# Will this change to a Trainium2 kernel pass its check?

The kernel runs 3 model parts in a row (ditl, santa, persimmon) on the 8 cores of one Trainium2 chip. It is written with Tile and Bass and kept as a source tree under src/, which a build step joins into one file. The check builds it, runs it in the instruction-level simulator with the race detector on, and compares the outputs with a reference. The source before the change passes.

## The change

~~~diff
--- a/src/ditl/layer.py
+++ b/src/ditl/layer.py
@@ -37,7 +37,6 @@
         env.stream.hold()
         weights.k(env, (1,))
         weights.v(env)
-        weights.mod(env, 1)
         mod.columns(env, m, 0, 1)
         ln.scale_first(env, m, turned)
         consts.build_sums(env)
@@ -52,9 +51,8 @@
                     exchange.scatter(cc, 2, dst[rows, h], own[rows], "R p S t -> S p R t", wait=last, acquire=dst[:])
         qkv.values(env, m)
         exchange.scatter(cc, 3, m.v[:, :, :, 0:64], m.vo[:].rearrange("p s (h f) -> p s h f", h=2), "R p S h f -> S p R h f", acquire=m.v[:])
-        mod.compute(env, m, 1, 1)
-        exchange.gather(cc, 4, m.z1[:], m.part1[:], "R i f -> S R (i f)")
         env.stream.hold()
+        weights.mod(env, 1)
         weights.out(env)
         weights.up(env, range(0, 8))
         mod.load_gates(env, m)
@@ -62,10 +60,11 @@
         attention.run(env, m)
         for g, mix in enumerate((m.mix0, m.mix1)):
             exchange.scatter(cc, 5, m.mixes[:, :, g, :], mix[:], "R p (S i) -> S p R i", wait=g == 1, acquire=m.mixes[:])
-        warm.up(env, 6, 7)
+        mod.compute(env, m, 1, 1)
+        exchange.gather(cc, 4, m.z1[:], m.part1[:], "R i f -> S R (i f)")
+        warm.up(env, 14, 7)
         mod.columns(env, m, 1, 1)
         mod.gate(env, m, 0, 0)
-        warm.up(env, 4, 7)
 def feed_forward_half(env, load_next):
     m = env.ditl
     out.run(env, m)
~~~

## Review

The diff moves weights.mod(env, 1) behind a stream hold and moves mod.compute and exchange.gather after attention.run in src/ditl/layer.py. This read asks what surrounds these calls in that file and which names and calls stand between the old and new places.

~~~text
$ cat -n src/ditl/layer.py | sed -n '1,80p'
1	from src.common import columns, consts, exchange, tokens, warm
2	from src.common.types import ACT, ALL
3	from src.ditl import attention, ffn, ln, mod, out, plan, qkv, weights
4	from src.santa import weights as santa_weights
5	def start(env):
6	    nc, m = env.nc, env.ditl
7	    nc.scalar.preload_act_table(ACT.Tanh)
8	    weights.mod(env, 0)
9	    mod.load(env, m)
10	    for i, (p, n, rows) in enumerate(tokens.own_rows(env.ins["ditl_x"], env.pid)):
11	        (nc.sync, nc.scalar)[i % 2].dma_start(out=m.x[p : p + n, :], in_=rows)
12	    weights.q(env)
13	    weights.k(env, (0,))
14	def vectors(env):
15	    pack = columns.Pack(env.ditl.rows)
16	    for name in ("b_mod", "b_q", "b_k", "b_up"):
17	        pack.load(env.nc.gpsimd, name, env.ins["ditl_" + name])
18	    qkv.load(env, env.ditl)
19	    return pack
20	def attention_half(env):
21	    nc, tc = env.nc, env.tc
22	    m = env.ditl = env.arena.table("a", plan.TABLE)
23	    nc.vector.memset(m.v[:], 1.0)
24	    landing = [m.z0[:], m.z1[:], m.q[0:64, 0], m.q[64:128, 1], m.k[0:64, 0], m.k[64:128, 1], m.v[:, :, :, 0:64], m.mixes[:]]
25	    with tc.collective(replica_groups=ALL, shared_outs=landing, sems=6) as cc:
26	        start(env)
27	        c = consts.build(env)
28	        pack = vectors(env)
29	        mod.silu(env, m)
30	        mod.compute(env, m, 0, 1)
31	        exchange.gather(cc, 0, m.z0[:], m.part0[:], "R i f -> S R (i f)")
32	        turned = ln.first(env, m)
33	        consts.build_rest(env)
34	        pack.turn(nc, env.arena.bank(7), c.ident)
35	        pack.out(nc, m.bmod[:], "b_mod", "b_up")
36	        qkv.prepare(env, m)
37	        env.stream.hold()
38	        weights.k(env, (1,))
39	        weights.v(env)
40	        weights.mod(env, 1)
41	        mod.columns(env, m, 0, 1)
42	        ln.scale_first(env, m, turned)
43	        consts.build_sums(env)
44	        warm.up(env, 5, 7)
45	        for i, (name, own, dst) in enumerate((("q", m.qo, m.q), ("k", m.ko, m.k))):
46	            qkv.turned(env, m, name, own, 48 + 8 * i, i)
47	            for h in range(2):
48	                rows, last = slice(64 * h, 64 * h + 64), h == 1
49	                if i == 0:
50	                    exchange.scatter(cc, 1, dst[rows, h], own[rows].rearrange("p s (g i) -> p s g i", g=2), "R p S g i -> S p g R i", wait=last, acquire=dst[:])
51	                else:
52	                    exchange.scatter(cc, 2, dst[rows, h], own[rows], "R p S t -> S p R t", wait=last, acquire=dst[:])
53	        qkv.values(env, m)
54	        exchange.scatter(cc, 3, m.v[:, :, :, 0:64], m.vo[:].rearrange("p s (h f) -> p s h f", h=2), "R p S h f -> S p R h f", acquire=m.v[:])
55	        mod.compute(env, m, 1, 1)
56	        exchange.gather(cc, 4, m.z1[:], m.part1[:], "R i f -> S R (i f)")
57	        env.stream.hold()
58	        weights.out(env)
59	        weights.up(env, range(0, 8))
60	        mod.load_gates(env, m)
61	        warm.up(env, 8, 7)
62	        attention.run(env, m)
63	        for g, mix in enumerate((m.mix0, m.mix1)):
64	            exchange.scatter(cc, 5, m.mixes[:, :, g, :], mix[:], "R p (S i) -> S p R i", wait=g == 1, acquire=m.mixes[:])
65	        warm.up(env, 6, 7)
66	        mod.columns(env, m, 1, 1)
67	        mod.gate(env, m, 0, 0)
68	        warm.up(env, 4, 7)
69	def feed_forward_half(env, load_next):
70	    m = env.ditl
71	    out.run(env, m)
72	    mod.gate(env, m, 1, 0)
73	    warm.up(env, 5, 7)
74	    out.norm_second(env, m)
75	    env.stream.hold()
76	    santa_weights.projections(env)
77	    weights.down(env, range(0, 2))
78	    load_next(env)
79	    ffn.up(env, m)
80	    weights.down(env, range(2, 8))
~~~

Lines 40, 55 and 56 of src/ditl/layer.py are the old places; out.run at line 71, mod.gate at lines 67 and 72 and mod.load_gates at line 60 touch the mod data. From weights.mod, weights.out and weights.up, this read asks how each weight tile is loaded, under which stream slots and in which order.

~~~text
$ cat -n src/ditl/weights.py | sed -n '1,60p'
1	from src.common.weights import tiled
2	def mod(env, part):
3	    cols = (slice(0, 2048), slice(2048, 6144))[part]
4	    env.stream.load(f"a_mod{part}", [128, cols.stop - cols.start], lambda t: [(t[:], env.ins["ditl_w_mod"][:, cols])], slot=part)
5	def rows(env, name, slots, js=None):
6	    for j in js if js is not None else range(len(slots)):
7	        env.stream.load(f"a_{name}{j}", [128, 4, 1024], lambda t, j=j: [(t[:], tiled(env.ins[f"ditl_w_{name}"], 4 * j, 4))], slot=slots[j])
8	def q(env, js=None):
9	    rows(env, "q", (2, 3), js)
10	def k(env, js=None):
11	    rows(env, "k", (4, 5), js)
12	def v(env):
13	    rows(env, "v", (6, 7))
14	def out(env):
15	    rows(env, "o", (8, 9))
16	def up(env, js):
17	    for j in js:
18	        part = (512 * j, 512 * j + 512)
19	        env.stream.load(f"a_up{j}", [128, 8, 512], lambda t, part=part: [(t[:], tiled(env.ins["ditl_w_up"], 0, 8, part))], slot=(10, 11, 0, 1, 2, 3, 4, 5)[j])
20	def down(env, js):
21	    rows(env, "down", (6, 7, 10, 11, 0, 1, 2, 3), js)
~~~

The loads name fixed slots: line 4 gives mod part 1 slot 1, and line 19 gives a_up3 slot 1 as well, loaded by line 59 of src/ditl/layer.py, now ahead of the read in mod.compute. From env.stream.load and hold, this read of src/common/stream.py asks what happens when a slot is loaded again before use.

~~~text
$ cat -n src/common/stream.py | sed -n '1,60p'
1	from src.common.types import BF16, KB
2	SLOT = 8 * KB
3	SLOTS = 12
4	RING = 104 * KB
5	CACHE = 80 * KB
6	class Stream:
7	    def __init__(self, env):
8	        self.env, self.loads = env, {}
9	        self.sems = [env.tc.alloc_semaphore(f"slot{i}") for i in range(SLOTS + 3)]
10	        self.gate, self.held, self.opened, self.passed = env.tc.alloc_semaphore("gate"), 0, 0, 0
11	        self.paused = env.tc.alloc_semaphore("paused")
12	    def hold(self):
13	        self.held += 1
14	    def pause(self):
15	        self.held += 1
16	        self.passed = self.held
17	        with self.env.tc.tile_critical(name="pause", done={(self.paused, 1): []}):
18	            self.env.nc.sync.wait_ge(self.gate, self.held)
19	            self.env.nc.sync.nop().then_inc(self.paused, 1)
20	    def go(self, engine):
21	        self.opened += 1
22	        engine.nop().then_inc(self.gate, 1)
23	    def load(self, name, shape, srcs, slot):
24	        at = RING + slot * SLOT if slot < SLOTS else CACHE + (slot - SLOTS) * SLOT
25	        t = self.env.arena.place(f"w_{name}", shape, BF16, at)
26	        parts, done, sem = srcs(t), {}, self.sems[slot]
27	        with self.env.tc.tile_critical(name=f"load_{name}", done=done):
28	            if self.passed < self.held:
29	                self.passed = self.held
30	                self.env.nc.sync.wait_ge(self.gate, self.held)
31	            for view, src in parts:
32	                self.env.nc.sync.dma_start(out=view, in_=src).then_inc(sem, 16)
33	            done[(sem, 16 * len(parts))] = [t[:]]
34	        self.loads[name] = t
35	        return t
36	    def get(self, name):
37	        return self.loads[name]
~~~

Lines 24-25 place a load in slots 0 to 11 at RING plus slot times SLOT, and the one wait written in load is on gate, at line 30, if a hold has not been passed; whether the second placement evicts the first is left to env.arena.place. This grep over src asks where place is defined and where place, go, hold, pause and get are called, so the gate count and the overlap rule can be followed.

~~~text
$ grep -rnE 'def place|\.place\(|stream\.(go|hold|pause|get)\(|class Arena|evict|release' src
src/ditl/layer.py:37:        env.stream.hold()
src/ditl/layer.py:57:        env.stream.hold()
src/ditl/layer.py:75:    env.stream.hold()
src/ditl/mod.py:18:    nc, c, n, w = env.nc, env.consts, TILES[part], env.stream.get(f"a_mod{part}")
src/ditl/mod.py:37:            env.stream.go(nc.tensor)
src/ditl/attention.py:15:                env.stream.go(nc.tensor)
src/ditl/ffn.py:11:            ps, w = a.bank(4 + j % 4), env.stream.get(f"a_up{j}")
src/ditl/ffn.py:32:            w = env.stream.get(f"a_down{k // 4}")
src/ditl/qkv.py:14:    ws = [env.stream.get(f"a_{name}{j}") for j in range(2)]
src/ditl/qkv.py:37:    ws = [env.stream.get(f"a_v{j}") for j in range(2)]
src/ditl/out.py:15:    ws = [env.stream.get(f"a_o{j}") for j in range(2)]
src/ditl/out.py:24:                env.stream.go(nc.tensor)
src/common/arena.py:4:class Arena:
src/common/arena.py:12:    def place(self, name, shape, dtype, at):
src/common/arena.py:21:            setattr(out, name, self.place(f"{layer}_{name}", shape, dtype, at))
src/common/stream.py:25:        t = self.env.arena.place(f"w_{name}", shape, BF16, at)
src/santa/layer.py:27:        env.stream.hold()
src/santa/layer.py:32:        env.stream.hold()
src/santa/layer.py:65:    stream.hold()
src/santa/layer.py:71:            stream.pause()
src/santa/layer.py:77:            stream.pause()
src/santa/layer.py:88:        stream.pause()
src/santa/layer.py:93:        stream.pause()
src/santa/layer.py:98:        stream.pause()
src/santa/layer.py:100:        stream.pause()
src/santa/layer.py:105:        stream.pause()
src/santa/layer.py:109:        stream.pause()
src/santa/layer.py:115:        stream.pause()
src/santa/layer.py:121:        stream.pause()
src/santa/fold.py:14:    nc, wkv, wq = env.nc, env.stream.get("b_kv"), env.stream.get("b_q")
src/santa/fold.py:28:    nc, wkv, wq, ps = env.nc, env.stream.get("b_kv"), env.stream.get("b_q"), env.arena.bank(6)
src/santa/ffn.py:7:    ws = [env.stream.get(f"b_up{j}") for j in range(4)]
src/santa/ffn.py:20:                env.stream.go(nc.tensor)
src/santa/ffn.py:25:        env.stream.go(nc.tensor)
src/santa/ffn.py:31:    ws = [env.stream.get(f"b_down{j}") for j in range(4)]
src/santa/ffn.py:42:        env.stream.go(nc.tensor)
src/santa/qkv.py:31:                            env.stream.go(nc.tensor)
src/santa/out.py:10:    ws = [env.stream.get(f"b_o{j}") for j in range(8)]
src/santa/out.py:18:                    env.stream.go(nc.tensor)
src/persimmon/proj.py:6:    ws = [env.stream.get(f"c_w{n}") for n in "qkv"]
(47 lines in all)
~~~

The grep showed place at src/common/arena.py line 12, and go in src/ditl/mod.py line 37 and src/ditl/attention.py line 15, among other places. This read of src/common/arena.py asks how placement over an address already held by a live tile is treated.

~~~text
$ cat -n src/common/arena.py | sed -n '1,50p'
1	from src.common.types import F32, KB, P
2	SLAB = 207 * KB
3	BANK = 512
4	class Arena:
5	    def __init__(self, nc, stack):
6	        self.nc = nc
7	        self.base = -(-nc.sbuf_base // 32) * 32
8	        self.slab = stack.enter_context(nc.sbuf_tensor("slab", [P, SLAB // 4], F32))
9	        assert nc.sbuf_base == self.base + SLAB
10	        pairs = [nc.alloc_psum_tensor(f"pair{i}", [P, 2, BANK], F32) for i in range(2)]
11	        self.psum = [pairs[0], pairs[0], pairs[1], pairs[1], *(nc.alloc_psum_tensor(f"bank{i}", [P, 1, BANK], F32) for i in range(4, 8))]
12	    def place(self, name, shape, dtype, at):
13	        size = 4 if dtype == F32 else 2
14	        for d in shape[1:]:
15	            size *= d
16	        assert at % 32 == 0 and at + size <= SLAB, (name, at, size)
17	        return self.nc.alloc_sbuf_tensor_at(name, list(shape), dtype, offset=self.base + at)
18	    def table(self, layer, rows):
19	        out = Table()
20	        for name, (shape, dtype, at) in rows.items():
21	            setattr(out, name, self.place(f"{layer}_{name}", shape, dtype, at))
22	        return out
23	    def bank(self, i, n=1):
24	        return self.psum[i][:, :, :] if n == 2 else self.psum[i][:, i % 2 if i < 4 else 0, :]
25	    def banks(self, *which):
26	        return list({id(self.psum[i]): self.psum[i] for i in which}.values())
27	class Table:
28	    pass
~~~

The grep also showed that src/ditl/mod.py holds the stream.get of a_mod{part} at line 18 and a go on tensor at line 37. This read asks under which condition that go fires, what mod.compute reads and writes, and which banks and columns it uses.

~~~text
$ cat -n src/ditl/mod.py | sed -n '1,75p'
1	from src.common.section import section
2	from src.common.types import ACT, ADD, MUL
3	from src.ditl import config as cfg
4	TILES = (16, 32)
5	def load(env, m):
6	    env.nc.scalar.dma_start(out=m.cond[:], in_=env.ins["ditl_cond"][:, :])
7	def load_gates(env, m):
8	    for g, first in enumerate((cfg.GATE1, cfg.GATE2)):
9	        env.nc.sync.dma_start(out=m.bgate[:, g, :], in_=env.ins["ditl_b_mod"][first : first + 1024].unsqueeze(0))
10	def silu(env, m):
11	    nc, c, ps = env.nc, env.consts, env.arena.bank(1)[:, 0:1]
12	    nc.scalar.activation(m.th[:], m.cond[:], ACT.Tanh, scale=0.5)
13	    nc.vector.tensor_scalar(out=m.th[:], in0=m.th[:], scalar1=1.0, scalar2=0.5, op0=ADD, op1=MUL)
14	    nc.vector.tensor_tensor(out=m.srow[:], in0=m.th[:], in1=m.cond[:], op=MUL)
15	    nc.tensor.matmul(ps, m.srow[:], c.ones[0:1, 0:1], start=True, stop=True)
16	    nc.vector.tensor_copy(m.sc[:], ps)
17	def compute(env, m, part, which):
18	    nc, c, n, w = env.nc, env.consts, TILES[part], env.stream.get(f"a_mod{part}")
19	    ps, t, rows = env.arena.bank(0), env.arena.bank(1), (m.part0, m.part1)[part]
20	    with section(env, f"a_mod{part}", which) as s:
21	        for i in range(n):
22	            last = nc.tensor.matmul(ps[:, i : i + 1], w[:, i * 128 : (i + 1) * 128], m.sc[:], start=True, stop=True)
23	        nc.vector.wait_ge(s.pe.sem, s.pe.up(last))
24	        nc.tensor.wait_ge(s.dve.sem, s.dve.up(nc.vector.tensor_copy(m.own[:, 0:n], ps[:, 0:n])))
25	        k = s.pe.up(nc.tensor.transpose(t[0:n, 0:128], m.own[:, 0:n], c.ident32[:]))
26	        nc.vector.wait_ge(s.pe.sem, k)
27	        s.dve.up(nc.vector.tensor_copy(rows[:], t[0:n, 0:128]))
28	        s.free(s.pe, w, m.sc, m.own, c.ident32, *env.arena.banks(0))
29	        s.free(s.dve, m.own, rows, *env.arena.banks(0))
30	def columns(env, m, part, which):
31	    nc, c, n, z = env.nc, env.consts, TILES[part], (m.z0, m.z1)[part]
32	    ps, first = env.arena.bank(0), 16 * part
33	    with section(env, f"a_columns{part}", which) as s:
34	        for i in range(n):
35	            last = nc.tensor.matmul(ps[:, i : i + 1], z[:, i * 128 : (i + 1) * 128], c.ones[0:8, 0:1], start=True, stop=True)
36	        if part == 0:
37	            env.stream.go(nc.tensor)
38	        nc.vector.wait_ge(s.pe.sem, s.pe.up(last))
39	        k = s.dve.up(nc.vector.tensor_tensor(out=m.cols[:, first : first + n], in0=ps[:, 0:n], in1=m.bmod[:, first : first + n], op=ADD))
40	        nc.vector.wait_ge(s.dve.sem, k)
41	        scale = m.cols[:, (cfg.C_SCALE1, cfg.C_SCALE2)[part] :][:, 0:8]
42	        s.dve.up(nc.vector.tensor_scalar_add(scale, scale, 1.0))
43	        s.free(s.pe, z, c.ones, *env.arena.banks(0))
44	        s.free(s.dve, m.cols, m.bmod, *env.arena.banks(0))
45	def gate(env, m, g, which):
46	    nc, c, a, first = env.nc, env.consts, env.arena, (cfg.GATE1, cfg.GATE2)[g] - 2048
47	    out = (m.gate0, m.gate1)[g]
48	    with section(env, f"a_gate{g}", which) as s:
49	        for half in range(2):
50	            bank, cols = a.bank(4 + half), slice(first + half * 512, first + half * 512 + 512)
51	            nc.tensor.matmul(bank, c.ones[0:8, :], m.z1[:, cols], start=True, stop=False)
52	            n = s.pe.up(nc.tensor.matmul(bank, c.ones[0:1, :], m.bgate[:, g, half * 512 : (half + 1) * 512], start=False, stop=True))
53	            nc.scalar.wait_ge(s.pe.sem, n)
54	            s.act.up(nc.scalar.copy(out[:, half * 512 : (half + 1) * 512], bank))
55	        s.free(s.pe, m.z1, m.bgate, c.ones, *a.banks(4, 5))
56	        s.free(s.act, out, *a.banks(4, 5))
~~~

Arena.place only sets an address, so a_mod1 and a_up3 share the 8 KB of slot 1; compute reads w at src/ditl/mod.py line 22, and line 37's go runs for part 0 alone. This grep over lib/concourse asks where overlapping fixed allocations, overwritten reads and tile_critical are treated.

~~~text
$ grep -rnE 'def tile_critical|overlap|another tensor|uninit|unwritten|stale|alloc_sbuf_tensor_at|clobber|owner' lib/concourse
(library or docs, not printed)
~~~

src/ditl/mod.py line 20 wraps compute in section, and line 28 hands w to s.free, which may decide when slot 1 may be overwritten. This read of src/common/section.py asks what a section declares to Tile about the tiles it reads.

~~~text
$ cat -n src/common/section.py | sed -n '1,50p'
1	from contextlib import contextmanager
2	ENGINES = ("pe", "act", "dve", "pool", "sp")
3	class Count:
4	    def __init__(self, sem):
5	        self.sem, self.n = sem, 0
6	    def up(self, inst, by=1):
7	        inst.then_inc(self.sem, by)
8	        self.n += by
9	        return self.n
10	class Section:
11	    def __init__(self, sems, done):
12	        self.done = done
13	        for name, sem in zip(ENGINES, sems):
14	            setattr(self, name, Count(sem))
15	    def free(self, count, *tensors, at=None):
16	        self.done.setdefault((count.sem, count.n if at is None else at), []).extend(t[:] for t in tensors)
17	@contextmanager
18	def section(env, name, which=0):
19	    done = {}
20	    s = Section(env.sems[which], done)
21	    with env.tc.tile_critical(name=name, done=done):
22	        yield s
23	        for e in ENGINES:
24	            c = getattr(s, e)
25	            if c.n:
26	                done.setdefault((c.sem, c.n), [])
~~~

The lib grep listed tile_critical at lib/concourse/tile_rust.pyi line 849, and section.py line 16 records views of w for the done table; neither decides the overlapping placement. This grep over docs asks how Tile treats tensors that share bytes and reads of overwritten ones.

~~~text
$ grep -rnE 'overlap|same address|same bytes|alloc_sbuf_tensor_at|another tensor|no longer|bad read' docs
(library or docs, not printed)
~~~

The grep in lib pointed to tile_critical in lib/concourse/tile_rust.pyi at line 849, the call that both load and section use. This read asks how the done table and automatic dependencies order one critical block after another on shared memory.

~~~text
$ cat -n lib/concourse/tile_rust.pyi | sed -n '849,925p'
(library or docs, not printed)
~~~

docs/trainium-docs/programming-models/02-tile.md line 154 says that tensors which alloc_sbuf_tensor_at puts on shared bytes under different names count as aliases, and that outside section bodies and at their edges Tile orders accesses to them as if they overlapped within one tensor; the stub gave only the signature. Hazards: slot 1 overwritten before compute; sc, own or part1 sharing bytes with attention; the gate. This read of src/ditl/plan.py, imported at layer.py line 3, asks where the table tiles lie.

~~~text
$ cat -n src/ditl/plan.py | sed -n '1,60p'
1	from src.common.types import BF16, F32, KB
2	A = 4 * KB
3	TABLE = {
4	    "x": ([128, 1024], BF16, A),
5	    "x1": ([128, 1024], F32, A + 2 * KB),
6	    "xn": ([128, 1024], BF16, A + 6 * KB),
7	    "work": ([128, 64], F32, A + 8 * KB),
8	    "own": ([128, 32], F32, A + 8 * KB + 256),
9	    "cond": ([1, 128], BF16, A + 40 * KB),
10	    "th": ([1, 128], F32, A + 41 * KB),
11	    "srow": ([1, 128], BF16, A + 42 * KB),
12	    "sc": ([128, 1], BF16, A + 8 * KB + 448),
13	    "cols": ([128, 48], F32, A + 8 * KB + 480),
14	    "bmod": ([128, 96], F32, A + 8 * KB + 672),
15	    "rows": ([96, 128], BF16, A + 9 * KB + 32),
16	    "part0": ([16, 128], BF16, A + 9 * KB + 288),
17	    "part1": ([32, 128], BF16, A + 9 * KB + 544),
18	    "y": ([128, 1024], BF16, A + 10 * KB),
19	    "pt": ([128, 2, 8, 512], BF16, A + 12 * KB),
20	    "hid": ([128, 32, 128], BF16, A + 28 * KB),
21	    "h": ([128, 8, 128], BF16, A + 28 * KB),
22	    "qo": ([128, 8, 128], BF16, A + 30 * KB),
23	    "ko": ([128, 8, 128], BF16, A + 32 * KB),
24	    "vo": ([128, 8, 128], BF16, A + 34 * KB),
25	    "brow": ([128, 1024], BF16, A + 76 * KB),
26	    "q": ([128, 2, 2, 8, 64], BF16, A + 44 * KB),
27	    "k": ([128, 2, 8, 128], BF16, A + 48 * KB),
28	    "v": ([128, 8, 2, 65], BF16, A + 52 * KB),
29	    "mw": ([128, 4, 128], BF16, A + 54 * KB + 256),
30	    "mixq": ([128, 8, 128], BF16, A + 55 * KB + 256),
31	    "rec": ([128, 4, 4], F32, A + 57 * KB + 256),
32	    "mix0": ([128, 512], BF16, A + 58 * KB),
33	    "mix1": ([128, 512], BF16, A + 59 * KB),
34	    "mixes": ([128, 8, 2, 64], BF16, A + 60 * KB),
35	    "h2": ([128, 8, 128], BF16, A + 62 * KB),
36	    "gate0": ([128, 1024], F32, A + 68 * KB),
37	    "gate1": ([128, 1024], F32, A + 72 * KB),
38	    "tmp": ([128, 1024], F32, A + 80 * KB),
39	    "z0": ([8, 2048], BF16, A + 84 * KB),
40	    "z1": ([8, 4096], BF16, A + 88 * KB),
41	    "bgate": ([1, 2, 1024], BF16, A + 96 * KB),
42	}
~~~

The remaining gate hazard is whether attention opens the second hold before the moved mod.compute needs a_mod1. From the go at line 15 found by the grep, this read of src/ditl/attention.py asks when it fires, what attention reads before it, and which banks and tiles it uses.

~~~text
$ cat -n src/ditl/attention.py | sed -n '1,65p'
1	from src.ditl.pipeline import Pipeline, Unit
2	from src.common.section import section
3	from src.common.types import AX, BF16, MUL
4	from src.ditl import config as cfg
5	def unit(env, m, g, h):
6	    nc, c, index = env.nc, env.consts, 2 * g + h
7	    lo, free = 64 * h, 64 - 64 * h
8	    queries = m.q[:, h, g].rearrange("p r i -> p (r i)")
9	    keys = m.k[:, h].rearrange("p r t -> p (r t)")
10	    def score(i):
11	        def f(pair, b):
12	            q = queries[:, i * 128 : (i + 1) * 128]
13	            last = nc.tensor.matmul(pair[:, b, :], q, keys[:, b * 512 : (b + 1) * 512], start=True, stop=True)
14	            if index + i + b == 0:
15	                env.stream.go(nc.tensor)
16	            return last
17	        return f
18	    def maxima(i):
19	        return lambda pair: (pair.rearrange("p b f -> p (b f)"), m.mw[:, index, free + i : free + i + 1])
20	    def key(j):
21	        def f(bank):
22	            last = nc.tensor.matmul(bank, keys[:, j * 128 : (j + 1) * 128], queries, start=True, stop=True)
23	            return last, bank, m.pt[:, index % 2, j, :]
24	        return f
25	    def turn(t):
26	        return nc.tensor.transpose(t, m.mw[:, index, :], c.ident[:])
27	    def shift(t):
28	        out = queries[free : free + 64].rearrange("p (b f) -> p b f", b=4)
29	        src = t[free : free + 64].unsqueeze(1).broadcast_to([64, 4, 128])
30	        return nc.vector.tensor_tensor(out=out, in0=src, in1=c.blocks[free : free + 64], op=MUL)
31	    def weigh(j, bank):
32	        for i in range(4):
33	            last = nc.tensor.matmul(bank[:, 65 * i : 65 * i + 65], m.pt[:, index % 2, j, i * 128 : (i + 1) * 128], m.v[:, j, h, :],
34	                                    start=j == 0 and i == 0, stop=j == 7, skip_group_check=True)
35	        return last
36	    def norm(s, bank):
37	        out = bank[:, 0:260].rearrange("p (t f) -> p t f", t=4)
38	        rec = m.rec[:, index, :]
39	        n = s.dve.up(nc.vector.reciprocal(rec, out[:, :, 64]))
40	        nc.vector.wait_ge(s.dve.sem, n)
41	        s.dve.up(nc.vector.tensor_tensor(out=m.mixq[:, 4 * g : 4 * g + 4, lo : lo + 64], in0=out[:, :, 0:64],
42	                                         in1=rec.unsqueeze(2).broadcast_to([128, 4, 64]), op=MUL))
43	    def after(s, bank, n):
44	        t, mix = bank.bitcast(BF16)[:, 0:512], (m.mix0, m.mix1)[g]
45	        nc.tensor.wait_ge(s.dve.sem, n)
46	        for i in range(4):
47	            last = nc.tensor.transpose(t[:, i * 128 : (i + 1) * 128], m.mixq[:, 4 * g + i, :], c.ident[:])
48	        nc.scalar.wait_ge(s.pe.sem, s.pe.up(last))
49	        s.act.up(nc.scalar.copy(mix[:], t))
50	        s.free(s.act, mix)
51	    return Unit([score(i) for i in range(4)], [maxima(i) for i in range(4)], turn, shift, [key(j) for j in range(8)], weigh, norm, after if h else None)
52	def run(env, m):
53	    c = env.consts
54	    with section(env, "a_attention") as s:
55	        Pipeline(env, s, cfg.SCALE).run([unit(env, m, g, h) for g in range(2) for h in range(2)])
56	        s.free(s.pe, m.q, m.k, m.v, m.pt, m.mw, m.mixq, c.ident, *env.arena.banks(*range(8)))
57	        s.free(s.dve, m.q, m.mw, m.rec, m.mixq, c.blocks, *env.arena.banks(*range(8)))
58	        s.free(s.act, m.pt, *env.arena.banks(*range(8)))
~~~

Attention opens the gate at attention.py line 15 with a nop on tensor behind the first score matmul, which reads q and k; plan.py puts own, sc and part1 clear of pt, which starts at A + 12 KB. The slot 1 reuse decides, and nothing read closes it. Exchange bodies were not opened, so gather order stays open. Does the changed kernel fail as a bad read?

## Verdict

1. The change places the load of a_mod1 after the second hold, and mod.compute and gather 4 after attention and its scatters.
2. Slot 1: weights.py line 4 puts a_mod1 there (4096 bf16 columns, 8 KB, the whole slot). Line 19 puts a_up3 (8 x 512 bf16, also 8 KB) there too; layer.py line 59 loads it.
3. Before, mod.compute at line 55 read a_mod1 ahead of line 59. Arena.place sets only an address; by 02-tile.md line 154, two such tensors with different names on shared bytes are aliases, and outside section bodies and at their edges accesses to them are ordered as if they overlapped within one tensor, so the a_up3 load came after that read.
4. Now the program order is load a_mod1, load a_up3, mod.compute. Alias order likely makes the second load wait for the first, and compute wait for the second. The matmuls at mod.py line 22 then read bytes that belong to a_up3.
5. Gate: mod.py line 37 opens the first hold, attention.py line 15 the second, with a nop on tensor behind the first score matmul, which reads q and k. Deadlock is unlikely.
6. Other memory: plan.py puts own, sc and part1 between A + 8 KB and A + 10 KB; pt begins at A + 12 KB and the other attention tiles of plan.py at A + 44 KB or above.
7. Open: exchange.py was not read; the order of gather 4 after scatter 5 is untested. The bad read of slot 1 would come first and weighs most.

Forecast: bad read.

## The check

~~~text
tile_stack_ditl_santa_persimmon.py: 50 modules, 1711 lines
E   concourse.bass_interp.WorkerFailure: Worker process crashed during simulation: 1 (exit code 1), 2 (exit code 1), 3 (exit code 1), 4 (exit code 1), 5 (exit code 1), 6 (exit code 1), 7 (exit code 1), 8 (exit code 1)
E   Worker 1 raised RuntimeError: Attempt to read data for sbuf tensor timed_kernel/w_a_mod1_536 (id: 67) accessed memory that's potentially conflicting with
E     - timed_kernel/w_a_up3_567 (debug: Some(OpDebugInfo(OpDebugInfoData { op_name: None, tensorizer_id: None, filename: Some("tile_stack_ditl_santa_persimmon.py"), lineno: Some(35), bass_funcname: Some("common_arena__Arena.place"), kernel_name: Some("test_tile_stack_ditl_santa_persimmon:timed_kernel"), 
E    [len(self.mem_ids) = 194]
E   caused by RuntimeError: in instruction I-1039: OpDebugInfo(OpDebugInfoData { op_name: None, tensorizer_id: None, filename: Some("tile_stack_ditl_santa_persimmon.py"), lineno: Some(592), bass_funcname: Some("ditl_mod__compute"), kernel_name: Some("test_tile_stack_ditl_santa_persimmon:timed_kernel"), 
E   (The other workers' errors are in this exception's `raised`, and on stderr.)
1 failed
~~~

## Finding the cause

The check failed on a bad read: a_mod1 read in compute conflicts with a_up3, the reuse of slot 1. The order of gather 4 after scatter 5 was left open. This read of src/common/exchange.py asks what semaphores gather and scatter use.

~~~text
$ cat -n src/common/exchange.py | sed -n '1,60p'
1	from src.common.types import ADD
2	class Due:
3	    total = {}
4	def _land(cc, slot, inc, wait, acquire, sources=()):
5	    key = (id(cc), slot)
6	    Due.total[key] = Due.total.get(key, 0) + inc
7	    if wait:
8	        cc.wait_inc(cc.sems[slot], Due.total.pop(key), acquire=[acquire], acquire_for_writing=list(sources))
9	def gather(cc, slot, dst, src, pattern, wait=True, acquire=None):
10	    inc = cc.remote_dma_broadcast_einops(dst, src, remote_sem=cc.sems[slot], repeat=pattern)
11	    _land(cc, slot, inc, wait, dst if acquire is None else acquire)
12	def scatter(cc, slot, dst, src, pattern, wait=True, acquire=None, **sizes):
13	    inc = cc.remote_dma_broadcast_einops(dst, src, remote_sem=cc.sems[slot], rearrange=pattern, sizes=sizes or None)
14	    _land(cc, slot, inc, wait, dst if acquire is None else acquire)
15	def reduce(cc, slot, dst, src, pattern, **sizes):
16	    inc = cc.remote_dma_broadcast_einops(dst, src, remote_sem=cc.sems[slot], reduce=pattern, op=ADD, sizes=sizes or None)
17	    _land(cc, slot, inc, True, dst, [src])
~~~

exchange.py gives gather 4 its own semaphore, cc.sems[4], separate from scatter 5, and the lines show no shared count; the engine was not shown. A cure could place a_mod1 in a slot that is idle between the reads of the v weights and weights.down. This grep over src asks which loads name slots.

~~~text
$ grep -rnE 'slot=|stream\.load\(|rows\(env|weights\.(down|projections|out|up|mod)|slots' src
src/ditl/layer.py:8:    weights.mod(env, 0)
src/ditl/layer.py:10:    for i, (p, n, rows) in enumerate(tokens.own_rows(env.ins["ditl_x"], env.pid)):
src/ditl/layer.py:55:        weights.mod(env, 1)
src/ditl/layer.py:56:        weights.out(env)
src/ditl/layer.py:57:        weights.up(env, range(0, 8))
src/ditl/layer.py:75:    santa_weights.projections(env)
src/ditl/layer.py:76:    weights.down(env, range(0, 2))
src/ditl/layer.py:79:    weights.down(env, range(2, 8))
src/ditl/layer.py:85:    for p, n, rows in (tokens.all_rows(env.outs[0])[i] for i in parts):
src/ditl/weights.py:4:    env.stream.load(f"a_mod{part}", [128, cols.stop - cols.start], lambda t: [(t[:], env.ins["ditl_w_mod"][:, cols])], slot=part)
src/ditl/weights.py:5:def rows(env, name, slots, js=None):
src/ditl/weights.py:6:    for j in js if js is not None else range(len(slots)):
src/ditl/weights.py:7:        env.stream.load(f"a_{name}{j}", [128, 4, 1024], lambda t, j=j: [(t[:], tiled(env.ins[f"ditl_w_{name}"], 4 * j, 4))], slot=slots[j])
src/ditl/weights.py:9:    rows(env, "q", (2, 3), js)
src/ditl/weights.py:11:    rows(env, "k", (4, 5), js)
src/ditl/weights.py:13:    rows(env, "v", (6, 7))
src/ditl/weights.py:15:    rows(env, "o", (8, 9))
src/ditl/weights.py:19:        env.stream.load(f"a_up{j}", [128, 8, 512], lambda t, part=part: [(t[:], tiled(env.ins["ditl_w_up"], 0, 8, part))], slot=(10, 11, 0, 1, 2, 3, 4, 5)[j])
src/ditl/weights.py:21:    rows(env, "down", (6, 7, 10, 11, 0, 1, 2, 3), js)
src/santa/layer.py:15:    weights.out(env, range(4))
src/santa/layer.py:28:        weights.out(env, range(4, 8))
src/santa/layer.py:29:        weights.up(env, (0, 1))
src/santa/layer.py:33:        weights.up(env, (2, 3))
src/santa/layer.py:66:    weights.down(env)
src/santa/weights.py:4:    load("b_kv", [128, 2, 2, 8, 128], lambda t: [(t[:, i], ins[n].rearrange("(h p k) c -> p h k c", **shape)) for i, n in enumerate(("santa_w_k", "santa_w_v"))], slot=8)
src/santa/weights.py:5:    load("b_q", [128, 2, 8, 256], lambda t: [(t[:], ins["santa_w_q"].rearrange("(h p k) c -> p h k c", **shape))], slot=9)
src/santa/weights.py:8:        env.stream.load(f"b_o{j}", [128, 2, 2048], lambda t, j=j: [(t[:], tiled(env.ins["santa_w_o"], 2 * j, 2))], slot=4 + j)
src/santa/weights.py:11:        env.stream.load(f"b_up{j}", [128, 4, 1024], lambda t, j=j: [(t[:], tiled(env.ins["santa_w_up"], 4 * j, 4))], slot=j)
src/santa/weights.py:14:        env.stream.load(f"b_down{j}", [128, 2, 2048], lambda t, j=j: [(t[:], tiled(env.ins["santa_w_down"], 2 * j, 2))], slot=4 + j)
src/persimmon/layer.py:15:    weights.out(env)
src/persimmon/weights.py:4:        env.stream.load(f"c_k{j}", [128, 8, 512], lambda t, j=j: [(t[:], w[:, 8 * j : 8 * j + 8, :])], slot=12 + j)
src/persimmon/weights.py:8:        env.stream.load(f"c_v{j}", [128, 8, 512], lambda t, j=j: [(t[:], w[:, 8 * j : 8 * j + 8, :])], slot=8 + j)
src/persimmon/weights.py:11:    env.stream.load(f"c_w{n}", [128, 16, 256], lambda t: [(t[:], env.ins[f"persimmon_w_{n}"].rearrange("(p k) c -> p k c", k=16))], slot=9 + i)
src/persimmon/weights.py:13:    env.stream.load("c_o", [128, 16, 256], lambda t: [(t[:], env.ins["persimmon_w_o"].rearrange("(k p) c -> p k c", p=128))], slot=11)
~~~

The search for an idle slot turns on when the v weights are last read; the stream.get grep placed that at src/ditl/qkv.py line 37. This read asks which section reads a_v0 and a_v1 and whether it frees them to Tile before the second hold.

~~~text
$ cat -n src/ditl/qkv.py | sed -n '1,60p'
1	from src.common import bias
2	from src.common.section import section
3	from src.common.types import ACT, ADD
4	def load(env, m):
5	    bias.load(env.nc.gpsimd, m.brow, [env.ins[name][:] for name in ("ditl_b_v", "ditl_b_o", "ditl_b_down")])
6	def prepare(env, m):
7	    nc = env.nc
8	    for h, lo in ((0, 64), (1, 0)):
9	        nc.vector.memset(m.q[lo : lo + 64, h], 0.0)
10	        nc.vector.memset(m.k[lo : lo + 64, h], 1.0)
11	    nc.vector.memset(m.mw[:], 0.0)
12	def turned(env, m, name, out, first, which):
13	    nc, a = env.nc, env.arena
14	    ws = [env.stream.get(f"a_{name}{j}") for j in range(2)]
15	    banks = (0, 1) if name == "q" else (4, 5)
16	    with section(env, f"a_{name}", which) as s:
17	        for half, b in enumerate(banks):
18	            ps = a.bank(b)
19	            for i in range(4):
20	                for k in range(8):
21	                    w = ws[k // 4][:, k % 4, (4 * half + i) * 128 : (4 * half + i + 1) * 128]
22	                    last = nc.tensor.matmul(ps[:, i * 128 : (i + 1) * 128], w, m.h[:, k, :], start=k == 0, stop=k == 7)
23	            n, pairs = s.pe.up(last), slice(4 * half, 4 * half + 4)
24	            col = m.bmod[:, first + 4 * half : first + 4 * half + 4]
25	            if half == 0:
26	                nc.vector.wait_ge(s.pe.sem, n)
27	                s.dve.up(nc.vector.tensor_tensor(out=out[:, pairs, :], in0=ps.rearrange("p (s t) -> p s t", s=4), in1=col.unsqueeze(2).broadcast_to([128, 4, 128]), op=ADD))
28	            else:
29	                nc.scalar.wait_ge(s.pe.sem, n)
30	                for i in range(4):
31	                    s.act.up(nc.scalar.activation(out[:, 4 + i, :], ps[:, i * 128 : (i + 1) * 128], ACT.Identity, bias=col[:, i : i + 1]))
32	        s.free(s.pe, m.h, *ws, *a.banks(*banks))
33	        s.free(s.dve, out, m.bmod, *a.banks(banks[0]))
34	        s.free(s.act, out, m.bmod, *a.banks(banks[1]))
35	def values(env, m):
36	    nc, a, c = env.nc, env.arena, env.consts
37	    ws = [env.stream.get(f"a_v{j}") for j in range(2)]
38	    with section(env, "a_v") as s:
39	        for half in range(2):
40	            ps, cols = a.bank(6 + half), slice(512 * half, 512 * half + 512)
41	            bias.start(nc, ps, c.ones, m.brow, 0, cols)
42	            for k in range(8):
43	                last = nc.tensor.matmul(ps, m.h[:, k, :], ws[k // 4][:, k % 4, cols], start=False, stop=k == 7)
44	            eng, up, copy = ((nc.vector, s.dve, nc.vector.tensor_copy), (nc.scalar, s.act, nc.scalar.copy))[half]
45	            eng.wait_ge(s.pe.sem, s.pe.up(last))
46	            up.up(copy(m.vo[:, 4 * half : 4 * half + 4, :].rearrange("p s f -> p (s f)"), ps))
47	        s.free(s.pe, m.h, m.brow, c.ones, *ws, *a.banks(6, 7))
48	        s.free(s.dve, m.vo, *a.banks(6))
49	        s.free(s.act, m.vo, *a.banks(7))
~~~

Alias rules decide whether a load in a slot waits for its last reader; an earlier grep of the docs pointed to docs/trainium-docs/programming-models/02-tile.md lines 154 to 160. This read asks how aliases are ordered.

~~~text
$ cat -n docs/trainium-docs/programming-models/02-tile.md | sed -n '146,166p'
(library or docs, not printed)
~~~

The slot list shows slots 6 and 7 held by the v weights and then by weights.down, loaded after the third hold; qkv.py line 47 lists a_v0 as freed, and 02-tile.md line 154 says Tile orders accesses to aliases (different names, put on shared bytes by alloc_sbuf_tensor_at) outside section bodies and at their edges. Does the check pass with a_mod1 in slot 6?

The message names a read of a_mod1 in mod.compute that meets bytes last written through a_up3. src/ditl/weights.py line 4 puts a_mod1 into slot 1, and line 19 puts a_up3 there too; both fill the 8 KB. The change moved mod.compute(env, m, 1, 1) from before weights.up(env, range(0, 8)) to after attention.run, so in program order slot 1 is loaded for a_mod1, loaded again for a_up3, and only then read as a_mod1. No wait can bring the first bytes back. The moved mod.compute line set it off. Slot 6 is idle there: a_v0 is last read in qkv.values before the second hold, and a_down0 is loaded after the third hold, following mod.compute.

~~~diff
--- a/src/ditl/weights.py
+++ b/src/ditl/weights.py
@@ -1,7 +1,7 @@
 from src.common.weights import tiled
 def mod(env, part):
     cols = (slice(0, 2048), slice(2048, 6144))[part]
-    env.stream.load(f"a_mod{part}", [128, cols.stop - cols.start], lambda t: [(t[:], env.ins["ditl_w_mod"][:, cols])], slot=part)
+    env.stream.load(f"a_mod{part}", [128, cols.stop - cols.start], lambda t: [(t[:], env.ins["ditl_w_mod"][:, cols])], slot=(0, 6)[part])
 def rows(env, name, slots, js=None):
     for j in js if js is not None else range(len(slots)):
         env.stream.load(f"a_{name}{j}", [128, 4, 1024], lambda t, j=j: [(t[:], tiled(env.ins[f"ditl_w_{name}"], 4 * j, 4))], slot=slots[j])
~~~

The check likely passes. The a_mod1 load waits for the reads of a_v0, a_up3 goes to slot 1 with no earlier holder, and a_down0 waits for the matmuls of mod.compute. Attention should keep its earlier start. The order of gather 4 after scatter 5 is the residual risk.

~~~text
tile_stack_ditl_santa_persimmon.py: 50 modules, 1711 lines
Relative error of output 0 in the simulator: 2.339e-03
Relative error of output 1 in the simulator: 4.617e-03
Relative error of output 2 in the simulator: 4.890e-03
1 passed
~~~

## Why

In src/ditl/weights.py, line 4 placed a_mod1 in slot 1, and line 19 places a_up3 there too; each fills its 8 KB. The change moved mod.compute(env, m, 1, 1) in src/ditl/layer.py behind weights.up(env, range(0, 8)), so in program order a_up3 was loaded between the load of a_mod1 and its read. The first run failed on that read, in ditl_mod__compute, as "potentially conflicting with" w_a_up3. The patch changed only the slot of a_mod1, from 1 to 6, and the second run passed with gather 4 still after scatter 5; this isolates the shared slot. To carry away: before the change and in the version that passed, no other load into a_mod1's slot stood in program order between its load and its read by mod.compute; in the failing version a_up3 stood there.

Read before the verdict: src/ditl/layer.py:1-80, src/ditl/weights.py:1-60, src/common/stream.py:1-60, src/common/arena.py:1-50, src/ditl/mod.py:1-75, src/common/section.py:1-50, lib/concourse/tile_rust.pyi:849-925, src/ditl/plan.py:1-60, src/ditl/attention.py:1-65.
